# Will this change to a Trainium2 kernel pass its check?

The kernel runs 3 model parts in a row (gptneo, yuan, nllbd) on the 8 cores of one Trainium2 chip. It is written with Tile and Bass and kept as a source tree under src/, which a build step joins into one file. The check builds it, runs it in the instruction-level simulator with the race detector on, and compares the outputs with a reference. The source before the change passes.

## The change

~~~diff
--- a/src/common/consts.py
+++ b/src/common/consts.py
@@ -9,7 +9,7 @@
         self.mask = place("mask", [P, P], BF16, 768)
         self.ones = place("ones", [P, P], BF16, 1024)
         nc.vector.memset(self.ones[:], 1.0)
-        self.block = place("block", [P, 4], FP32, 2080)
+        self.block = place("block", [P, 8], FP32, 2080)
         self.minus_half = place("minus_half", [P, 1], FP32, 2048)
         self.spare = place("spare", [P, 1], FP32, 3136)
         nc.vector.memset(self.minus_half[:], -0.5)
@@ -20,5 +20,5 @@
         nc = env.nc
         nc.gpsimd.memset(self.mask[:], 0.0)
         nc.gpsimd.affine_select(out=self.mask[:], in_=self.mask[:], compare_op=ALU.is_ge, fill=MASKED, base=0, pattern=[[-1, P]], channel_multiplier=1)
-        nc.vector.tensor_reduce(out=self.block[:], in_=self.eye32[:].rearrange("p (c s) -> p c s", c=4), axis=AX.X, op=ALU.add)
+        nc.vector.tensor_reduce(out=self.block[:], in_=self.eye32[:].rearrange("p (c s) -> p c s", c=8), axis=AX.X, op=ALU.add)
 
--- a/src/gptneo/hand.py
+++ b/src/gptneo/hand.py
@@ -43,7 +43,7 @@
         turned = env.arena.bank(f"neo_out{h}", 6 + h, [P, CORES, P], BF16)
         for r in range(CORES):
             nc.tensor.transpose(turned[:, r, :], stream_block(gath, r, h), env.consts.eye[:])
-        evac.copy(nc, "act" if h else "dve", whole[:, h, :, :], turned[:])
+        evac.copy(nc, "act", whole[:, h, :, :], turned[:])
     return whole
 def store(env, whole):
     return env.nc.sync.dma_start(out=env.outs[0][:, :], in_=whole[:].rearrange("p h r n -> p (h r n)"))
--- a/src/nllbd/plan.py
+++ b/src/nllbd/plan.py
@@ -43,8 +43,8 @@
     PLAN[f"x_{b}"] = ([P, P], FP32, "act", 26 * KB + 512 + i * 1024)
     PLAN[f"base_{b}"] = ([P, P], FP32, "act", 27 * KB + i * 1024)
     PLAN[f"base16_{b}"] = ([P, P], BF16, "act", 29 * KB + 512 + i * 256)
-    PLAN[f"small_{b}"] = ([P, 16], FP32, "act", 30 * KB + 256 + i * 128)
-    PLAN[f"bias_{b}"] = ([P, COLUMNS[b] // P], FP32, "act", 30 * KB + 320 + i * 128)
+    PLAN[f"small_{b}"] = ([P, 16], FP32, "vectors", 3584 + i * 128)
+    PLAN[f"bias_{b}"] = ([P, COLUMNS[b] // P], FP32, "vectors", 3648 + i * 128)
 PLAN["mean_a"] = ([P, COLUMNS["a"]], BF16, "keys", 62 * KB)
 PLAN["mean_c"] = ([P, COLUMNS["c"]], BF16, "keys", 63 * KB + 512)
 PLAN["mean_m"] = ([P, COLUMNS["m"]], BF16, "act", 24 * KB + 512)
--- a/src/schedule.py
+++ b/src/schedule.py
@@ -20,7 +20,7 @@
 from src.yuan import keys, rope, scores, soft, values
 from src.yuan import project as yuan_project
 from src.yuan import weights as yuan_weights
-from src.yuan.config import HEADS, KEY_PIECES, PIECES, STAGES
+from src.yuan.config import HEADS, KEY_PIECES, OCTS, PIECES, STAGES
 from src.yuan.plan import PLAN as YUAN
 ALL = {ENGINE.SP, ENGINE.PE, ENGINE.Activation, ENGINE.DVE, ENGINE.Pool}
 def run(tc, ins, outs):
@@ -58,7 +58,7 @@
     trig = rope.angles(env, yuan, second)
     output_bias = weights.residual_biases(env, nllbd, second)
     yuan_project.fold_gain(env, second, qkv, 0, 16)
-    env.warm.spin(84)
+    env.warm.spin(50)
     small = yuan("small")
     by_head, turned = [], 0
     def turn(n):
@@ -71,7 +71,7 @@
             turned += 1
             if len(stages) < KEY_PIECES:
                 stages.append(yuan_weights.load_keys(env, yuan, len(stages)))
-    own, gath = neo_hand.settle(env, neo, got, second, parts)
+    own, gath = own_gath = neo_hand.settle(env, neo, got, second, parts)
     turn(9)
     banks = yuan_project.banks(env)
     rstd = yuan_project.scale(env, gath, small)
@@ -93,16 +93,14 @@
     weights.load(env, nllbd, tiles, "w_a", "wo")
     own_scores = soft.own_scores(env, yuan, q, k, small)
     p, diag = soft.weights(env, yuan, scores.by_sequence(env, yuan, raw), own_scores, small)
-    pz = soft.turn(env, yuan, p)
+    spread, pz = soft.turn(env, p), yuan("pz")
+    soft.spread(env, pz, spread, 0, OCTS // 4)
+    soft.spread(env, pz, spread, OCTS // 4, OCTS)
     mix = values.bank(env)
     for g in range(PIECES):
         values.piece(env, mix, vals[g], pz, g)
         if g == 0:
             values.new_position(env, mix, v_new, diag)
-        if g == PIECES // 2:
-            whole = neo_hand.output(env, neo, gath)
-        if g >= PIECES - 4:
-            env.warm.spin(2)
     mixT = values.finish(env, yuan, mix)
     part = yuan_hand.project(env, yuan, mixT, wo, 0)
     got = yuan_hand.scatter(env, yuan, part, 0)
@@ -114,7 +112,8 @@
     yuan_hand.settle(env, got, own, mine, 0)
     gath = yuan_gath = yuan_hand.announce(env, yuan, got, own, mine)
     center.subtract(env, mid, mean)
-    env.warm.spin(18)
+    whole = neo_hand.output(env, neo, own_gath[1])
+    env.warm.spin(6)
     raw = attend.banks(env, "a", P)
     attend.masks(env, raw, env.consts.mask[:])
     out = project.product(env, gath, mid, "a", (0, 1, 4))
@@ -135,11 +134,12 @@
     memT = nllbd("memT")
     for i in range(SB):
         memory.turn(env, nllbd, tiles, i, memT)
+    kcT = memory.keys(env, nllbd, tiles, memT, second.col("nllbd_b_ck"))
     mid = center.gains(env, nllbd, second, tiles, "c")
     x, gath = hand.settle(env, nllbd, got, base, "a")
     mean, bias = fold("c", mid)
     center.subtract(env, mid, mean)
-    kcT = memory.keys(env, nllbd, tiles, memT, second.col("nllbd_b_ck"))
+    vc = memory.values(env, nllbd, tiles, memT)
     out = project.product(env, gath, mid, "c", (0,))
     small, arrived = project.scale(env, nllbd, gath, "c")
     base = hand.base(env, nllbd, x[:], output_bias["c"], "c")
@@ -150,7 +150,7 @@
     raw = attend.banks(env, "c", SB * P)
     attend.scores(env, raw, qT, kcT)
     p = attend.soft(env, nllbd, raw, small, "c")
-    vc = memory.values(env, nllbd, tiles, memT)
+    env.warm.spin(6)
     mixT = attend.mixed(env, nllbd, p, [vc[:, i, :] for i in range(SB)], second.col("nllbd_b_cv"), "c")
     part = hand.project(env, nllbd, "c", lambda n: [(mixT[:], tiles["wco"][:, n * 512 : (n + 1) * 512])])
     got = hand.scatter(env, nllbd, part, "c")
--- a/src/yuan/config.py
+++ b/src/yuan/config.py
@@ -20,11 +20,12 @@
 KEY_PIECES = HEADS * PAST // POSITIONS
 STAGES = 8
 PASSING, SHORT = 7, 1024
-RUN = 4
-BLOCKS = 4
+RUN = 8
+SEQUENCES = 4
+BLOCKS = SEQUENCES * HEADS
 ROWS = P // BLOCKS
-QUADS = P * HEADS // BLOCKS
-PIECE = 4
-PIECES = QUADS // PIECE
+OCTS = P // SEQUENCES
+PIECE = 2
+PIECES = OCTS // PIECE
 QKV_PIECE = 4
 
--- a/src/yuan/plan.py
+++ b/src/yuan/plan.py
@@ -1,6 +1,6 @@
 from src.common.arena import KB
 from src.common.kinds import BF16, CORES, FP32, P
-from src.yuan.config import BLOCKS, E, HE, HEADS, KD, KEY_PIECES, PAST, PIECE, PIECES, POSITIONS, QKV_PIECE, QUADS, RUN, STAGES
+from src.yuan.config import BLOCKS, E, HE, HEADS, KD, KEY_PIECES, PAST, PIECE, PIECES, POSITIONS, QKV_PIECE, OCTS, RUN, STAGES
 PLAN = {
     "cos": ([P, 64], FP32, "const", 2368),
     "sin": ([P, 64], FP32, "const", 2624),
@@ -13,7 +13,7 @@
     "qT": ([P, P, HEADS], BF16, "act", 5 * KB + 512),
     "scores": ([P, HEADS, P], FP32, "act", 6 * KB),
     "p": ([P, HEADS, PAST], BF16, "act", 7 * KB),
-    "pz": ([P, QUADS, RUN, BLOCKS], BF16, "act", 8 * KB + 512),
+    "pz": ([P, OCTS, RUN, BLOCKS], BF16, "act", 20 * KB),
     "diag": ([P, HEADS, P], BF16, "act", 10 * KB + 512),
     "mixT": ([P, HEADS, P], BF16, "act", 11 * KB),
     "small": ([P, 32], FP32, "act", 11 * KB + 512),
--- a/src/yuan/soft.py
+++ b/src/yuan/soft.py
@@ -1,6 +1,6 @@
 from src.common.kinds import ACT, ALU, AX, BF16, P
 from src.common.softmax import exponentials, normalise, row_shift
-from src.yuan.config import BLOCKS, HEADS, QUADS, ROWS, RUN, SCALE
+from src.yuan.config import HEADS, ROWS, RUN, SCALE, SEQUENCES
 def own_scores(env, place, q, k, small):
     mine, scratch = small[:, 2:4], place("scratch")
     for h in range(HEADS):
@@ -26,18 +26,20 @@
     for h in range(HEADS):
         nc.gpsimd.tensor_scalar(out=diag[:, h, :], in0=env.consts.eye32[:], scalar1=mine[:, h : h + 1], scalar2=None, op0=ALU.mult)
     return p, diag
-def turn(env, place, p):
-    pz = place("pz")
+def turn(env, p):
     turned = env.arena.bank("yuan_p_turned", 4, [P, RUN, P], BF16)
     runs = p[:].rearrange("b h (s j) -> b j (h s)", j=RUN)
-    for j in range(RUN):
-        for u in range(2):
-            env.nc.tensor.transpose(turned[u * P // 2 : (u + 1) * P // 2, j, :], runs[:, j, :], env.consts.eye[:])
-    rows = turned[:].rearrange("p j (q u) -> p q j u", u=2)
-    for u in range(2):
-        wide = rows[:, :, :, u].unsqueeze(3).to_broadcast([P, QUADS, RUN, HEADS])
-        mine = env.consts.block[:, u * HEADS : (u + 1) * HEADS].unsqueeze(1).unsqueeze(1).to_broadcast([P, QUADS, RUN, HEADS])
-        env.nc.vector.tensor_tensor(out=pz[:, :, :, u * HEADS : (u + 1) * HEADS], in0=wide, in1=mine, op=ALU.mult)
-    assert BLOCKS * ROWS == P
-    return pz
+    rows = HEADS * ROWS
+    for u in range(SEQUENCES):
+        for j in range(RUN):
+            env.nc.tensor.transpose(turned[u * rows : (u + 1) * rows, j, :], runs[:, j, :], env.consts.eye[:])
+    return turned
+def spread(env, pz, turned, first, last):
+    n = last - first
+    rows = turned[:].rearrange("p j (q u) -> p q j u", u=SEQUENCES)
+    for u in range(SEQUENCES):
+        cut = slice(u * HEADS, (u + 1) * HEADS)
+        wide = rows[:, first:last, :, u].unsqueeze(3).to_broadcast([P, n, RUN, HEADS])
+        mine = env.consts.block[:, cut].unsqueeze(1).unsqueeze(1).to_broadcast([P, n, RUN, HEADS])
+        env.nc.vector.tensor_tensor(out=pz[:, first:last, :, cut], in0=wide, in1=mine, op=ALU.mult)
 
--- a/src/yuan/values.py
+++ b/src/yuan/values.py
@@ -6,11 +6,11 @@
 def piece(env, mix, vals, pz, g):
     out = mix[:].rearrange("p b h -> p (b h)")
     for q in range(PIECE):
-        quad = g * PIECE + q
+        at = g * PIECE + q
         for j in range(RUN):
             first = g == 0 and q == 0 and j == 0
             last = g == PIECES - 1 and q == PIECE - 1 and j == RUN - 1
-            env.nc.tensor.matmul(out[:, quad * BLOCKS : (quad + 1) * BLOCKS], lhsT=vals[:, q, j, :], rhs=pz[:, quad, j, :], start=first, stop=last, skip_group_check=True)
+            env.nc.tensor.matmul(out[:, at * BLOCKS : (at + 1) * BLOCKS], lhsT=vals[:, q, j, :], rhs=pz[:, at, j, :], start=first, stop=last, skip_group_check=True)
 def new_position(env, mix, v_new, diag):
     for h in range(HEADS):
         env.nc.tensor.matmul(mix[:, :, h], lhsT=v_new[:, h, :], rhs=diag[:, h, :], start=False, stop=False, skip_group_check=True)
--- a/src/yuan/weights.py
+++ b/src/yuan/weights.py
@@ -1,5 +1,5 @@
 from src.common.kinds import P
-from src.yuan.config import HEADS, KD, PAST, PASSING, PIECE, POSITIONS, QKV_PIECE, RUN, SHORT
+from src.yuan.config import HEADS, KD, PAST, PASSING, PIECE, POSITIONS, QKV_PIECE, RUN, SEQUENCES, SHORT
 def load_qkv(env, place):
     chunks = []
     for i in range(KD // QKV_PIECE):
@@ -20,7 +20,8 @@
     return env.stream.load(tile, (tile[:], src), run=SHORT if g < PASSING else None)
 def load_values(env, place, g):
     tile = place(f"vals{g}")
-    src = env.ins["yuan_v_past"][g * PIECE * 2 : (g + 1) * PIECE * 2]
-    src = src.rearrange("(q u) h (s j) e -> (u h s) q (j e)", u=2, j=RUN)
+    n = PIECE * SEQUENCES
+    src = env.ins["yuan_v_past"][g * n : (g + 1) * n]
+    src = src.rearrange("(q u) h (s j) e -> (u h s) q (j e)", u=SEQUENCES, j=RUN)
     return env.stream.load(tile, (tile[:].rearrange("p q j e -> p q (j e)"), src))
 
~~~

## Review

The diff moves the tile pz to offset 20 KB of the region act, moves small_ and bias_ of nllbd to the region vectors, and widens block from 4 to 8 columns at 2080 of const. Which plan entries over the whole of src/ name the region act or vectors, and at which offsets do they lie?

~~~text
$ grep -rnE '"(act|vectors)"' src
src/gptneo/down.py:13:        evac.copy(nc, "act" if n % 2 else "dve", part[:, first : first + 4, half * P : (half + 1) * P], banks[n][:])
src/gptneo/norm.py:27:            evac.affine(nc, "dve" if j % 2 else "act", hT[:, k, :], turned[:, j, :], gain, bias)
src/gptneo/hand.py:46:        evac.copy(nc, "act" if h else "dve", whole[:, h, :, :], turned[:])
src/gptneo/plan.py:5:    "x": ([P, D], BF16, "act", 0),
src/gptneo/plan.py:6:    "xn": ([P, D], BF16, "act", 4 * KB),
src/gptneo/plan.py:7:    "hT": ([P, KD, P], BF16, "act", 8 * KB),
src/gptneo/plan.py:8:    "hidT": ([P, KU, P], BF16, "act", 12 * KB),
src/gptneo/plan.py:9:    "part": ([P, CORES, OWN], BF16, "act", 14 * KB),
src/gptneo/plan.py:10:    "got": ([P, CORES, OWN], BF16, "act", 18 * KB),
src/gptneo/plan.py:11:    "xown": ([P, 2, P], BF16, "act", 22 * KB),
src/gptneo/plan.py:12:    "pick": ([P, 2], BF16, "act", 22 * KB + 512),
src/gptneo/plan.py:13:    "own": ([P, 2, P], BF16, "act", 24 * KB),
src/gptneo/plan.py:14:    "square": ([P, OWN], FP32, "act", 24 * KB + 512),
src/gptneo/plan.py:15:    "msg": ([P, 129], FP32, "act", 25 * KB + 512),
src/gptneo/plan.py:16:    "gath": ([P, CORES, 129], FP32, "act", 26 * KB + 512),
src/gptneo/plan.py:17:    "whole": ([P, 2, CORES, P], BF16, "act", 30 * KB + 640),
src/gptneo/plan.py:18:    "stats": ([P, 4, 6], FP32, "act", 34 * KB + 640),
src/gptneo/plan.py:19:    "mv": ([P, 2], FP32, "act", 34 * KB + 736),
src/gptneo/plan.py:20:    "rstd": ([P, 1], FP32, "act", 34 * KB + 768),
src/gptneo/plan.py:21:    "shift": ([P, 1], FP32, "act", 34 * KB + 800),
src/nllbd/hand.py:18:        evac.copy(nc, "act" if n else "dve", part[:, n * 4 : (n + 1) * 4, :], y[:])
src/nllbd/hand.py:33:    evac.copy(env.nc, "act", msg[:, 0:64].bitcast(BF16), turned[:])
src/nllbd/project.py:21:        evac.scaled(env.nc, "act" if i % 2 else "dve", flat[:, i * n : (i + 1) * n], out[:], small[:, 2:3])
src/nllbd/plan.py:20:    "res": ([P, 3, P], FP32, "vectors", 2 * KB),
src/nllbd/plan.py:21:    "proj_a": ([P, 3, HE], BF16, "act", 0),
src/nllbd/plan.py:22:    "proj_c": ([P, 1, HE], BF16, "act", 768),
src/nllbd/plan.py:23:    "proj_m": ([P, KU, P], BF16, "act", 1 * KB),
src/nllbd/plan.py:24:    "qT_a": ([P, P], BF16, "act", 2 * KB),
src/nllbd/plan.py:25:    "kT_a": ([P, P], BF16, "act", 2 * KB + 256),
src/nllbd/plan.py:26:    "qT_c": ([P, P], BF16, "act", 2 * KB + 512),
src/nllbd/plan.py:27:    "p_a": ([P, 2, P], BF16, "act", 4 * KB),
src/nllbd/plan.py:28:    "p_c": ([P, 2, SOURCE], BF16, "act", 4 * KB + 512),
src/nllbd/plan.py:29:    "pT_a": ([P, 2, P], BF16, "act", 6 * KB),
src/nllbd/plan.py:30:    "pT_c": ([P, 2 * SB, P], BF16, "act", 6 * KB + 512),
src/nllbd/plan.py:31:    "mixT_a": ([P, P], BF16, "act", 8 * KB),
src/nllbd/plan.py:32:    "mixT_c": ([P, P], BF16, "act", 8 * KB + 256),
src/nllbd/plan.py:33:    "hidT": ([P, KU, P], BF16, "act", 9 * KB),
src/nllbd/plan.py:34:    "last": ([P, P], BF16, "act", 10 * KB),
src/nllbd/plan.py:43:    PLAN[f"x_{b}"] = ([P, P], FP32, "act", 26 * KB + 512 + i * 1024)
src/nllbd/plan.py:44:    PLAN[f"base_{b}"] = ([P, P], FP32, "act", 27 * KB + i * 1024)
(84 lines in all)
~~~

The grep listed, among the entries printed, neo gath at 26 KB + 512 of act with 8 x 129 FP32 (if CORES is 8), nllbd x_ at the same 26 KB + 512 and nllbd base_ at 27 KB; it stopped before the rest of nllbd/plan.py and before yuan/plan.py. The diff moves neo_hand.output, which reads gath. Which nllbd tiles does src/schedule.py place up to line 104, and where does it read gath?

~~~text
$ cat -n src/schedule.py | sed -n '26,104p'
26	def run(tc, ins, outs):
27	    with tc.sbuf_pool(name="arena", bufs=1) as sbuf, tc.psum_pool(name="banks", bufs=1) as psum:
28	        env = Env(tc, ins, outs, Arena(sbuf, psum))
29	        env.stream, env.exchange = Stream(env), Exchange(env)
30	        with tc.manual_schedule(engines=ALL):
31	            layers(env)
32	def layers(env):
33	    nc = env.nc
34	    neo, yuan, nllbd = (Placer(env.arena, name, plan) for name, plan in (("neo", NEO), ("yuan", YUAN), ("nllbd", NLLBD)))
35	    x = neo("x")
36	    env.stream.load(x, (x[:], env.ins["gptneo_x"][:, :]))
37	    first, second = Table(env, "first", 0, 5), Table(env, "second", 1024, 5)
38	    first.add("gptneo_g_m", "gptneo_b_m", "gptneo_b_up")
39	    second.add("gptneo_b_down", "yuan_g_a", "yuan_cos", "yuan_sin")
40	    for block in COLUMNS:
41	        second.add(f"nllbd_g_{block}", f"nllbd_b_{block}", *(f"nllbd_{b}" for b in BIASES[block]))
42	    second.add("nllbd_b_ck", "nllbd_b_cv", "nllbd_b_o", "nllbd_b_co", "nllbd_b_down")
43	    first.load()
44	    ups, downs = neo_weights.load_up(env, neo), neo_weights.load_down(env, neo, second.as_load())
45	    qkv = yuan_weights.load_qkv(env, yuan)
46	    env.consts, env.warm = Consts(env), Warm(env)
47	    pid = nc.gpsimd.partition_id()
48	    xn = neo_norm.scales(env, neo, x)
49	    first.turn(halves=False)
50	    hT = neo_norm.turn(env, neo, first, xn)
51	    env.consts.later(env)
52	    hidT = neo_up.run(env, neo, first, hT, ups)
53	    stages = [yuan_weights.load_keys(env, yuan, g) for g in range(STAGES)]
54	    part = neo_down.run(env, neo, hidT, downs)
55	    got = neo_hand.scatter(env, neo, part)
56	    second.turn()
57	    parts = neo_hand.own_parts(env, neo, x, second, pid)
58	    trig = rope.angles(env, yuan, second)
59	    output_bias = weights.residual_biases(env, nllbd, second)
60	    yuan_project.fold_gain(env, second, qkv, 0, 16)
61	    env.warm.spin(84)
62	    small = yuan("small")
63	    by_head, turned = [], 0
64	    def turn(n):
65	        nonlocal turned
66	        for _ in range(n):
67	            h = turned // (KEY_PIECES // HEADS)
68	            if h == len(by_head):
69	                by_head.append(yuan(f"keys{h}"))
70	            keys.turn(env, by_head[h], stages[turned], turned)
71	            turned += 1
72	            if len(stages) < KEY_PIECES:
73	                stages.append(yuan_weights.load_keys(env, yuan, len(stages)))
74	    own, gath = neo_hand.settle(env, neo, got, second, parts)
75	    turn(9)
76	    banks = yuan_project.banks(env)
77	    rstd = yuan_project.scale(env, gath, small)
78	    yuan_project.blocks(env, banks, gath, qkv, 0, 16)
79	    turn(2)
80	    held = rope.tiles(yuan)
81	    q = rope.rotate(env, held, banks[0], rstd, trig, 0)
82	    v_new = yuan_project.new_values(env, yuan, banks[1], rstd)
83	    turn(3)
84	    qT = rope.turn_queries(env, yuan, q)
85	    k = rope.rotate(env, held, banks[0], rstd, trig, 1)
86	    raw = scores.banks(env)
87	    scores.head(env, raw, by_head[0], qT, 0)
88	    turn(2)
89	    wo = yuan_weights.load_out(env, yuan)
90	    vals = [yuan_weights.load_values(env, yuan, g) for g in range(PIECES)]
91	    scores.head(env, raw, by_head[1], qT, 1)
92	    tiles = {}
93	    weights.load(env, nllbd, tiles, "w_a", "wo")
94	    own_scores = soft.own_scores(env, yuan, q, k, small)
95	    p, diag = soft.weights(env, yuan, scores.by_sequence(env, yuan, raw), own_scores, small)
96	    pz = soft.turn(env, yuan, p)
97	    mix = values.bank(env)
98	    for g in range(PIECES):
99	        values.piece(env, mix, vals[g], pz, g)
100	        if g == 0:
101	            values.new_position(env, mix, v_new, diag)
102	        if g == PIECES // 2:
103	            whole = neo_hand.output(env, neo, gath)
104	        if g >= PIECES - 4:
~~~

Lines 26 to 104 place no nllbd tile but those behind weights.load and residual_biases, and line 103 reads gath while the value pieces run. The rest of layers() in src/schedule.py follows. Which calls with the nllbd placer stand before, and which after, the line env.warm.spin(18), where the diff puts neo_hand.output(env, neo, own_gath[1])?

~~~text
$ cat -n src/schedule.py | sed -n '103,182p'
103	            whole = neo_hand.output(env, neo, gath)
104	        if g >= PIECES - 4:
105	            env.warm.spin(2)
106	    mixT = values.finish(env, yuan, mix)
107	    part = yuan_hand.project(env, yuan, mixT, wo, 0)
108	    got = yuan_hand.scatter(env, yuan, part, 0)
109	    mid = center.gains(env, nllbd, second, tiles, "a")
110	    part = yuan_hand.project(env, yuan, mixT, wo, 1)
111	    fold = lambda block, mid: (center.means(env, nllbd, mid, block), center.biases(env, nllbd, second, tiles, block))
112	    mean, bias = fold("a", mid)
113	    mine = yuan("own")
114	    yuan_hand.settle(env, got, own, mine, 0)
115	    gath = yuan_gath = yuan_hand.announce(env, yuan, got, own, mine)
116	    center.subtract(env, mid, mean)
117	    env.warm.spin(18)
118	    raw = attend.banks(env, "a", P)
119	    attend.masks(env, raw, env.consts.mask[:])
120	    out = project.product(env, gath, mid, "a", (0, 1, 4))
121	    small, arrived = project.scale(env, nllbd, gath, "a")
122	    rest = part
123	    base = hand.base(env, nllbd, mine[:, 0, :], output_bias["a"], "a")
124	    env.stream.hold(arrived)
125	    weights.load(env, nllbd, tiles, "mem", "wck", "wcv", "w_c")
126	    held = project.scaled(env, nllbd, out, small, "a")
127	    qT = attend.turn(env, nllbd, "qT_a", held[:, 0, :], bias[:, 0:1], 5, "dve")
128	    kT = attend.turn(env, nllbd, "kT_a", held[:, 1, :], bias[:, 1:2], 6, "act")
129	    attend.scores(env, raw, qT, kT, masked=True)
130	    p = attend.soft(env, nllbd, raw, small, "a")
131	    env.warm.spin(8)
132	    mixT = attend.mixed(env, nllbd, p, [held[:, 2, :]], bias[:, 2:3], "a")
133	    part = hand.project(env, nllbd, "a", lambda n: [(mixT[:], tiles["wo"][:, n * 512 : (n + 1) * 512])])
134	    got = hand.scatter(env, nllbd, part, "a")
135	    memT = nllbd("memT")
136	    for i in range(SB):
137	        memory.turn(env, nllbd, tiles, i, memT)
138	    mid = center.gains(env, nllbd, second, tiles, "c")
139	    x, gath = hand.settle(env, nllbd, got, base, "a")
140	    mean, bias = fold("c", mid)
141	    center.subtract(env, mid, mean)
142	    kcT = memory.keys(env, nllbd, tiles, memT, second.col("nllbd_b_ck"))
143	    out = project.product(env, gath, mid, "c", (0,))
144	    small, arrived = project.scale(env, nllbd, gath, "c")
145	    base = hand.base(env, nllbd, x[:], output_bias["c"], "c")
146	    env.stream.hold(arrived)
147	    weights.load(env, nllbd, tiles, "wco", "w_m", "down")
148	    held = project.scaled(env, nllbd, out, small, "c")
149	    qT = attend.turn(env, nllbd, "qT_c", held[:, 0, :], bias[:, 0:1], 4, "dve")
150	    raw = attend.banks(env, "c", SB * P)
151	    attend.scores(env, raw, qT, kcT)
152	    p = attend.soft(env, nllbd, raw, small, "c")
153	    vc = memory.values(env, nllbd, tiles, memT)
154	    mixT = attend.mixed(env, nllbd, p, [vc[:, i, :] for i in range(SB)], second.col("nllbd_b_cv"), "c")
155	    part = hand.project(env, nllbd, "c", lambda n: [(mixT[:], tiles["wco"][:, n * 512 : (n + 1) * 512])])
156	    got = hand.scatter(env, nllbd, part, "c")
157	    mid = center.gains(env, nllbd, second, tiles, "m")
158	    mean = center.means(env, nllbd, mid, "m")
159	    env.warm.spin(6)
160	    x, gath = hand.settle(env, nllbd, got, base, "c")
161	    bias = center.biases(env, nllbd, second, tiles, "m")
162	    center.subtract(env, mid, mean)
163	    env.warm.spin(14)
164	    out = project.product(env, gath, mid, "m", (0, 1))
165	    small, arrived = project.scale(env, nllbd, gath, "m")
166	    base = hand.base(env, nllbd, x[:], output_bias["m"], "m")
167	    late = yuan_hand.scatter(env, yuan, rest, 1)
168	    wait_for(env.tc, neo_hand.store(env, whole).ins, arrived, "out_0 leaves the DMA engines to the exchange")
169	    held = project.scaled(env, nllbd, out, small, "m")
170	    hidT = hidden.turn(env, nllbd, held, bias)
171	    part = hand.project(env, nllbd, "m", lambda n: [(hidT[:, c, :], tiles["down"][:, c, n * 512 : (n + 1) * 512]) for c in range(4)])
172	    got = hand.scatter(env, nllbd, part, "m")
173	    first = yuan_hand.output(env, yuan, yuan_gath)
174	    yuan_hand.settle(env, late, own, mine, 1)
175	    rest = yuan_hand.gather_rest(env, yuan, mine)
176	    yuan_hand.store(env, first, rest)
177	    env.warm.spin(10)
178	    hand.finish(env, nllbd, got, base)
~~~

Before line 117 stand residual_biases, weights.load, center.gains and fold; project.scale at line 121 and hand.base at 123 follow. Open: new owners inside gath before the moved output, the range at vectors + 3584, pz at 20 KB, block at const + 2080, PSUM banks 6 and 7, engine order. In src/nllbd/plan.py, which offsets and widths do the remaining entries have?

~~~text
$ cat -n src/nllbd/plan.py | sed -n '1,60p'
1	from src.common.arena import KB
2	from src.common.kinds import BF16, CORES, FP32, P
3	from src.nllbd.config import COLUMNS, D, HE, KD, KU, SB, SOURCE, UNITS
4	PLAN = {
5	    "w_a": ([P, KD, 3 * HE], BF16, "keys", 0),
6	    "wo": ([P, D], BF16, "keys", 6 * KB),
7	    "w_c": ([P, KD, HE], BF16, "keys", 8 * KB),
8	    "wco": ([P, D], BF16, "keys", 10 * KB),
9	    "wck": ([P, KD, HE], BF16, "keys", 12 * KB),
10	    "wcv": ([P, KD, HE], BF16, "keys", 14 * KB),
11	    "w_m": ([P, KD, UNITS], BF16, "keys", 16 * KB),
12	    "down": ([P, KU, D], BF16, "keys", 24 * KB),
13	    "mem": ([P, SB, D], BF16, "keys", 32 * KB),
14	    "memT": ([P, KD, SOURCE], BF16, "keys", 38 * KB),
15	    "kcT": ([P, SOURCE], BF16, "keys", 44 * KB),
16	    "vc": ([P, SB, HE], BF16, "keys", 44 * KB + 768),
17	    "mid_a": ([P, KD, 3 * HE], BF16, "keys", 46 * KB),
18	    "mid_c": ([P, KD, HE], BF16, "keys", 52 * KB),
19	    "mid_m": ([P, KD, UNITS], BF16, "keys", 54 * KB),
20	    "res": ([P, 3, P], FP32, "vectors", 2 * KB),
21	    "proj_a": ([P, 3, HE], BF16, "act", 0),
22	    "proj_c": ([P, 1, HE], BF16, "act", 768),
23	    "proj_m": ([P, KU, P], BF16, "act", 1 * KB),
24	    "qT_a": ([P, P], BF16, "act", 2 * KB),
25	    "kT_a": ([P, P], BF16, "act", 2 * KB + 256),
26	    "qT_c": ([P, P], BF16, "act", 2 * KB + 512),
27	    "p_a": ([P, 2, P], BF16, "act", 4 * KB),
28	    "p_c": ([P, 2, SOURCE], BF16, "act", 4 * KB + 512),
29	    "pT_a": ([P, 2, P], BF16, "act", 6 * KB),
30	    "pT_c": ([P, 2 * SB, P], BF16, "act", 6 * KB + 512),
31	    "mixT_a": ([P, P], BF16, "act", 8 * KB),
32	    "mixT_c": ([P, P], BF16, "act", 8 * KB + 256),
33	    "hidT": ([P, KU, P], BF16, "act", 9 * KB),
34	    "last": ([P, P], BF16, "act", 10 * KB),
35	    "every": ([P, CORES, P], BF16, "qkv", 20 * KB),
36	}
37	for i, b in enumerate("acm"):
38	    at = i * 6656
39	    PLAN[f"part_{b}"] = ([P, CORES, P], BF16, "qkv", at)
40	    PLAN[f"got_{b}"] = ([P, CORES, P], BF16, "qkv", at + 2048)
41	    PLAN[f"gath_{b}"] = ([P, CORES, 70], FP32, "qkv", at + 4096)
42	    PLAN[f"msg_{b}"] = ([P, 70], FP32, "qkv", at + 6336)
43	    PLAN[f"x_{b}"] = ([P, P], FP32, "act", 26 * KB + 512 + i * 1024)
44	    PLAN[f"base_{b}"] = ([P, P], FP32, "act", 27 * KB + i * 1024)
45	    PLAN[f"base16_{b}"] = ([P, P], BF16, "act", 29 * KB + 512 + i * 256)
46	    PLAN[f"small_{b}"] = ([P, 16], FP32, "act", 30 * KB + 256 + i * 128)
47	    PLAN[f"bias_{b}"] = ([P, COLUMNS[b] // P], FP32, "act", 30 * KB + 320 + i * 128)
48	PLAN["mean_a"] = ([P, COLUMNS["a"]], BF16, "keys", 62 * KB)
49	PLAN["mean_c"] = ([P, COLUMNS["c"]], BF16, "keys", 63 * KB + 512)
50	PLAN["mean_m"] = ([P, COLUMNS["m"]], BF16, "act", 24 * KB + 512)
~~~

In nllbd/plan.py x_a, base_a and base16_a lie inside gath, mean_m is at 24 KB + 512, and old bias_a at 30 KB + 320 also lay inside gath; new small_ begins at 3584, where res, 3 x 128 x 4 bytes from 2 KB, ends, and new bias_ at 3648. Which yuan tiles of src/yuan/plan.py lie in act from 20 KB to 24 KB, where the diff puts pz, or inside gath?

~~~text
$ cat -n src/yuan/plan.py | sed -n '1,60p'
1	from src.common.arena import KB
2	from src.common.kinds import BF16, CORES, FP32, P
3	from src.yuan.config import BLOCKS, E, HE, HEADS, KD, KEY_PIECES, PAST, PIECE, PIECES, POSITIONS, QKV_PIECE, QUADS, RUN, STAGES
4	PLAN = {
5	    "cos": ([P, 64], FP32, "const", 2368),
6	    "sin": ([P, 64], FP32, "const", 2624),
7	    "nsin": ([P, 64], FP32, "const", 2880),
8	    "wo": ([P, HEADS, 2048], BF16, "wo", 0),
9	    "rot_a": ([P, 4, E], FP32, "act", 0),
10	    "rot_b": ([P, 4, E], FP32, "act", 2 * KB),
11	    "qk": ([P, 4, E], BF16, "act", 4 * KB),
12	    "v_new": ([P, HEADS, E], BF16, "act", 5 * KB),
13	    "qT": ([P, P, HEADS], BF16, "act", 5 * KB + 512),
14	    "scores": ([P, HEADS, P], FP32, "act", 6 * KB),
15	    "p": ([P, HEADS, PAST], BF16, "act", 7 * KB),
16	    "pz": ([P, QUADS, RUN, BLOCKS], BF16, "act", 8 * KB + 512),
17	    "diag": ([P, HEADS, P], BF16, "act", 10 * KB + 512),
18	    "mixT": ([P, HEADS, P], BF16, "act", 11 * KB),
19	    "small": ([P, 32], FP32, "act", 11 * KB + 512),
20	    "scratch": ([P, E], FP32, "act", 2 * KB),
21	    "part0": ([P, CORES, P], BF16, "act", 12 * KB),
22	    "part1": ([P, CORES, P], BF16, "act", 14 * KB),
23	    "got0": ([P, CORES, P], BF16, "act", 16 * KB),
24	    "got1": ([P, CORES, P], BF16, "act", 18 * KB),
25	    "first": ([P, CORES, P], BF16, "act", 20 * KB),
26	    "rest": ([P, CORES, P], BF16, "act", 22 * KB),
27	    "own": ([P, 2, P], BF16, "act", 35 * KB + 512),
28	    "msg": ([P, 70], FP32, "act", 36 * KB),
29	    "gath": ([P, CORES, 70], FP32, "act", 36 * KB + 320),
30	}
31	for i in range(KD // QKV_PIECE):
32	    PLAN[f"qkv{i}"] = ([P, QKV_PIECE, 3, HE], BF16, "qkv", i * QKV_PIECE * 3 * HE * 2)
33	for h in range(HEADS):
34	    PLAN[f"keys{h}"] = ([P, P, PAST], BF16, "keys", h * 32 * KB)
35	for g in range(KEY_PIECES):
36	    PLAN[f"stage{g}"] = ([P, POSITIONS, E], BF16, "big", 32 * KB + g % STAGES * 4 * KB)
37	for g in range(PIECES):
38	    PLAN[f"vals{g}"] = ([P, PIECE, RUN, E], BF16, "big", g * 4 * KB)
~~~

In src/yuan/plan.py pz's new 20 to 24 KB meets the yuan tiles first and rest, and no entry there lies inside gath; by the first grep's offsets neo got, xown and pick lie there too. Which other src/ lines own bytes of const or vectors, and which PSUM banks are taken?

~~~text
$ grep -rnE '"const"|"vectors"|place\("|\.bank\(|def (place|bank|take|claim|own)|arena\.(tile|at|place|take)|tile_from|release' src
src/gptneo/down.py:6:    banks = [env.arena.bank(f"neo_y{n}", 2 + n, [P, 4, P]) for n in range(4)]
src/gptneo/down.py:10:    part = place("part")
src/gptneo/norm.py:7:    stats, mv, rstd, shift = place("stats"), place("mv"), place("rstd"), place("shift")
src/gptneo/norm.py:11:    xn = place("xn")
src/gptneo/norm.py:18:    hT = place("hT")
src/gptneo/norm.py:20:        turned = env.arena.bank(f"neo_turned{i}", 6 + i, [P, 8, P], BF16)
src/gptneo/hand.py:8:def own_parts(env, place, x, table, pid):
src/gptneo/hand.py:10:    xown, pick = place("xown"), place("pick")
src/gptneo/hand.py:17:    got = place("got")
src/gptneo/hand.py:23:    own, msg, square = place("own"), place("msg"), place("square")
src/gptneo/hand.py:24:    total = env.arena.bank("neo_total", 0, [P, HALVES, P])
src/gptneo/hand.py:25:    turned = env.arena.bank("neo_own_turned", 1, [P, HALVES, P])
src/gptneo/hand.py:37:    gath = place("gath")
src/gptneo/hand.py:41:    nc, whole = env.nc, place("whole")
src/gptneo/hand.py:43:        turned = env.arena.bank(f"neo_out{h}", 6 + h, [P, CORES, P], BF16)
src/gptneo/up.py:5:    banks = [env.arena.bank(f"neo_pre{i}", i, [P, 4, P], FP32) for i in range(2)]
src/gptneo/up.py:10:    hidT = place("hidT")
src/nllbd/hand.py:14:        y = env.arena.bank(f"nllbd_y_{block}{n}", n, [P, 4, P])
src/nllbd/hand.py:27:    total = env.arena.bank(f"nllbd_total_{block}", 2, [P, P])
src/nllbd/hand.py:31:    turned = env.arena.bank(f"nllbd_own_{block}", 3, [P, P])
src/nllbd/hand.py:37:    last, every = place("last"), place("every")
src/nllbd/hand.py:38:    total = env.arena.bank("nllbd_total_m", 2, [P, P])
src/nllbd/project.py:11:    outs = [env.arena.bank(f"nllbd_proj_{block}{i}", bank, [P, n]) for i, bank in enumerate(banks)]
src/nllbd/plan.py:20:    "res": ([P, 3, P], FP32, "vectors", 2 * KB),
src/nllbd/memory.py:5:    turned = env.arena.bank(f"nllbd_mem{i}", 6 + i % 2, [P, KD, P], BF16)
src/nllbd/memory.py:11:    raw = env.arena.bank("nllbd_kc", 6, [HE, SOURCE])
src/nllbd/memory.py:14:    out = place("kcT")
src/nllbd/memory.py:18:    raw = env.arena.bank("nllbd_vc", 7, [P, SB, HE])
src/nllbd/memory.py:22:    out = place("vc")
src/nllbd/weights.py:8:    out = place("res")
src/nllbd/weights.py:9:    raw = env.arena.bank("nllbd_res", 5, [P, 3, P])
src/nllbd/prepare.py:14:    banks = [env.arena.bank(f"nllbd_lift_{block}{i}", 6 + i, [P, n]) for i in range(2)]
src/nllbd/attend.py:6:    turned = env.arena.bank(f"nllbd_{name}_turned", bank, [P, P], BF16)
src/nllbd/attend.py:11:def banks(env, block, n):
src/nllbd/attend.py:12:    return env.arena.bank(f"nllbd_scores_{block}", 2, [P, HEADS, 512])[:, :, :n]
src/nllbd/attend.py:36:    mix = env.arena.bank(f"nllbd_mix_{block}", 5, [HE, P])
src/nllbd/attend.py:38:        turned = env.arena.bank(f"nllbd_pT_{block}{h}", 4 - 4 * h, [P, blocks, P], BF16)
src/nllbd/hidden.py:6:    hidT = place("hidT")
src/nllbd/hidden.py:8:        turned = env.arena.bank(f"nllbd_hid{i}", 2 + i, [P, KU // 2, P], BF16)
src/nllbd/center.py:12:    raw = env.arena.bank(f"nllbd_mean_{block}", 6, [P, n])
(95 lines in all)
~~~

The grep showed, up to its limit, that neo_out takes banks 6 + h, nllbd_mean_ and nllbd_kc bank 6, nllbd_vc bank 7; it stopped at 40 of 95 lines, so the arena and the other owners of const and vectors were not shown. In src/common/arena.py, which nllbd/plan.py imports, what does a placement assert, and how wide are const, vectors and act?

~~~text
$ cat -n src/common/arena.py | sed -n '1,75p'
1	from src.common.kinds import FP32, P, WIDTH
2	KB = 1024
3	REGIONS = {}
4	def _stack(sizes):
5	    at = 0
6	    for name, size in sizes:
7	        REGIONS[name] = (at, size)
8	        at += size
9	    return at
10	SBUF_BYTES = _stack(
11	    [
12	        ("const", 4 * KB),
13	        ("vectors", 4 * KB),
14	        ("big", 64 * KB),
15	        ("keys", 64 * KB),
16	        ("qkv", 24 * KB),
17	        ("wo", 8 * KB),
18	        ("act", 39 * KB),
19	    ]
20	)
21	BANK = 2 * KB
22	BANKS = 8
23	class Arena:
24	    def __init__(self, sbuf, psum):
25	        self.pools = (sbuf, psum)
26	    def tile(self, name, shape, dtype, region, offset=0):
27	        size = WIDTH[dtype]
28	        for n in shape[1:]:
29	            size *= n
30	        start, room = REGIONS[region]
31	        assert offset % 32 == 0 and offset + size <= room, f"{name}: {offset}+{size} bytes in {region} ({room})"
32	        return self.pools[0].tile(list(shape), dtype, name=name, tag=name, offset=start + offset)
33	    def bank(self, name, first, shape, dtype=FP32):
34	        size = WIDTH[dtype]
35	        for n in shape[1:]:
36	            size *= n
37	        assert shape[0] <= P and first * BANK + size <= BANKS * BANK, name
38	        return self.pools[1].tile(list(shape), dtype, name=name, tag=name, offset=first * BANK)
39	class Placer:
40	    def __init__(self, arena, prefix, plan):
41	        self.arena, self.prefix, self.plan = arena, prefix, plan
42	    def __call__(self, name, suffix=""):
43	        shape, dtype, region, offset = self.plan[name]
44	        return self.arena.tile(f"{self.prefix}_{name}{suffix}", shape, dtype, region, offset)
~~~

In src/common/arena.py Arena.tile asserts size against const 4 KB, vectors 4 KB and act 39 KB, refuses offsets off 32 bytes, and passes the offset to a pool tile. Open: who else owns const 2080 to 2112 and vectors from 3584, which bank the warm matmuls write, what moved spins do. Which lines in src/common place tiles or banks, and how is spin written?

~~~text
$ grep -rnE 'arena\.|place\(|def |offset|spin|matmul|stack\(' src/common
src/common/warm.py:4:    def __init__(self, env):
src/common/warm.py:6:        self.zeros = env.arena.tile("warm_zeros", [P, WIDTH], BF16, "const", 3200)
src/common/warm.py:9:    def spin(self, n, bank=7):
src/common/warm.py:11:        out = self.env.arena.bank(f"warm{self.count}", bank, [P, WIDTH])
src/common/warm.py:13:            self.env.nc.tensor.matmul(out[:], lhsT=self.env.consts.eye[:], rhs=self.zeros[:], start=True, stop=True, skip_group_check=True)
src/common/arena.py:4:def _stack(sizes):
src/common/arena.py:10:SBUF_BYTES = _stack(
src/common/arena.py:24:    def __init__(self, sbuf, psum):
src/common/arena.py:26:    def tile(self, name, shape, dtype, region, offset=0):
src/common/arena.py:31:        assert offset % 32 == 0 and offset + size <= room, f"{name}: {offset}+{size} bytes in {region} ({room})"
src/common/arena.py:32:        return self.pools[0].tile(list(shape), dtype, name=name, tag=name, offset=start + offset)
src/common/arena.py:33:    def bank(self, name, first, shape, dtype=FP32):
src/common/arena.py:38:        return self.pools[1].tile(list(shape), dtype, name=name, tag=name, offset=first * BANK)
src/common/arena.py:40:    def __init__(self, arena, prefix, plan):
src/common/arena.py:42:    def __call__(self, name, suffix=""):
src/common/arena.py:43:        shape, dtype, region, offset = self.plan[name]
src/common/arena.py:44:        return self.arena.tile(f"{self.prefix}_{name}{suffix}", shape, dtype, region, offset)
src/common/stream.py:4:    def __init__(self, env):
src/common/stream.py:8:    def load(self, tile, *pieces, run=None):
src/common/stream.py:11:    def hold(self, instruction):
src/common/stream.py:13:    def together(self, loads, side=None, run=None):
src/common/order.py:2:def wait_for(tc, later, earlier, why):
src/common/evac.py:2:def copy(nc, engine, out, in_):
src/common/evac.py:7:def scaled(nc, engine, out, in_, scale):
src/common/evac.py:12:def affine(nc, engine, out, in_, scale, bias):
src/common/evac.py:17:def shifted(nc, engine, out, in_, bias, relu=False):
src/common/consts.py:4:    def __init__(self, env):
src/common/consts.py:6:        place = lambda name, shape, dtype, offset: env.arena.tile(name, shape, dtype, "const", offset)
src/common/consts.py:7:        self.eye32 = place("eye32", [P, P], FP32, 0)
src/common/consts.py:8:        self.eye = place("eye", [P, P], BF16, 512)
src/common/consts.py:9:        self.mask = place("mask", [P, P], BF16, 768)
src/common/consts.py:10:        self.ones = place("ones", [P, P], BF16, 1024)
src/common/consts.py:12:        self.block = place("block", [P, 4], FP32, 2080)
src/common/consts.py:13:        self.minus_half = place("minus_half", [P, 1], FP32, 2048)
src/common/consts.py:14:        self.spare = place("spare", [P, 1], FP32, 3136)
src/common/consts.py:19:    def later(self, env):
src/common/vectors.py:4:    def __init__(self, env, name, offset, bank):
src/common/vectors.py:6:        place = lambda what, dtype, at: env.arena.tile(f"{name}_{what}", [P, P], dtype, "vectors", offset + at)
src/common/vectors.py:7:        self.rows, self.cols, self.cols16 = place("rows", BF16, 0), place("cols", FP32, 256), place("cols16", BF16, 768)
src/common/vectors.py:10:    def add(self, *names):
(70 lines in all)
~~~

The printed lines leave block alone up to cos at 2368, the tables at vectors 0 to 2048 and res to 3584; spin places a new tile in bank 7. Closed by these offsets: const and vectors. The diff's transposes write 32 PSUM partitions from 0, 32, 64 and 96, where the old ones wrote 64. What does lib/concourse check of the PE's base partition or tile position?

~~~text
$ grep -rnE 'tile_position|base_partition.*(32|64|96)|start_partition.*(32|64|96)|\b96\b' lib/concourse
(library or docs, not printed)
~~~

Among the hits of the lib grep stands no refusal of base 96, so that point stays open. From the offsets in nllbd/plan.py, anything inside gath placed by center.gains, means or biases before the moved output would take bytes that the moved read still needs. Which function in src/nllbd places which f-string tile or bank?

~~~text
$ grep -rnE '^def |place\(f|\.bank\(f.*(mean|lift|proj)' src/nllbd
src/nllbd/hand.py:5:def base(env, place, x, bias, block):
src/nllbd/hand.py:6:    out, out16 = place(f"base_{block}"), place(f"base16_{block}")
src/nllbd/hand.py:10:def project(env, place, block, pairs):
src/nllbd/hand.py:12:    part = place(f"part_{block}")
src/nllbd/hand.py:20:def scatter(env, place, part, block):
src/nllbd/hand.py:21:    got = place(f"got_{block}")
src/nllbd/hand.py:24:def settle(env, place, got, residual, block):
src/nllbd/hand.py:26:    x, msg, gath = place(f"x_{block}"), place(f"msg_{block}"), place(f"gath_{block}")
src/nllbd/hand.py:36:def finish(env, place, got, residual):
src/nllbd/project.py:6:def scale(env, place, gath, block):
src/nllbd/project.py:7:    small = place(f"small_{block}")
src/nllbd/project.py:9:def product(env, gath, mid, block, banks):
src/nllbd/project.py:11:    outs = [env.arena.bank(f"nllbd_proj_{block}{i}", bank, [P, n]) for i, bank in enumerate(banks)]
src/nllbd/project.py:16:def scaled(env, place, outs, small, block):
src/nllbd/project.py:17:    held = place(f"proj_{block}")
src/nllbd/memory.py:4:def turn(env, place, tiles, i, memT):
src/nllbd/memory.py:10:def keys(env, place, tiles, memT, bias):
src/nllbd/memory.py:17:def values(env, place, tiles, memT):
src/nllbd/weights.py:3:def rows(env, name):
src/nllbd/weights.py:5:def memory_rows(env, name):
src/nllbd/weights.py:7:def residual_biases(env, place, table):
src/nllbd/weights.py:14:def load(env, place, tiles, *names):
src/nllbd/prepare.py:5:def weights(tiles, block):
src/nllbd/prepare.py:10:def run(env, place, tiles, row, block):
src/nllbd/prepare.py:13:    mean, lift = place(f"mean_{block}"), place(f"bias_{block}")
src/nllbd/prepare.py:14:    banks = [env.arena.bank(f"nllbd_lift_{block}{i}", 6 + i, [P, n]) for i in range(2)]
src/nllbd/attend.py:5:def turn(env, place, name, in_, bias, bank, engine):
src/nllbd/attend.py:11:def banks(env, block, n):
src/nllbd/attend.py:13:def masks(env, raw, mask):
src/nllbd/attend.py:16:def scores(env, raw, qT, kT, masked=False):
src/nllbd/attend.py:20:def soft(env, place, raw, small, block):
src/nllbd/attend.py:23:    p = place(f"p_{block}")
src/nllbd/attend.py:32:def mixed(env, place, p, values, bias, block):
src/nllbd/attend.py:35:    pT = place(f"pT_{block}")
src/nllbd/attend.py:46:    mixT = place(f"mixT_{block}")
src/nllbd/hidden.py:4:def turn(env, place, held, bias):
src/nllbd/center.py:4:def gains(env, place, table, tiles, block):
src/nllbd/center.py:5:    out = place(f"mid_{block}")
src/nllbd/center.py:10:def means(env, place, scaled, block):
src/nllbd/center.py:12:    raw = env.arena.bank(f"nllbd_mean_{block}", 6, [P, n])
(44 lines in all)
~~~

By the printed part of the list, base_ and base16_ are placed in hand.base, x_ in hand.settle and small_ in project.scale, which line order puts after the moved output; bias_ is listed in prepare.py and the diff moves it out of act. Still open is the legality of 32-row transposes into PSUM base 96. What do the pages in docs say of base partitions and column groups?

~~~text
$ grep -rnE 'tile_position|column group|col(umn)? (tile|strip)|quadrant|(0, ?32, ?64|32/64/96|0/32/64)|[Bb]ase partition|start(ing)? partition' docs
(library or docs, not printed)
~~~

The docs hits, docs/trainium-docs/engines/01-tensor-engine.md lines 431 and 432 among them, take the column tile from the PSUM slice's start, 96 included, so that point closes. Still open are stale names after QUADS goes, other users of block's columns, yuan's PSUM banks beside the larger bank 4, and the placers of bias_ and mean_. Which lines in src/ hold these?

~~~text
$ grep -rnE 'QUADS|BLOCKS|\bROWS\b|\bRUN\b|consts\.block|place\(f"(bias|mean|base16)|bank\(f?"yuan|own_gath|SEQUENCES|place\("(pz|first|rest)|soft\.turn' src
src/nllbd/hand.py:6:    out, out16 = place(f"base_{block}"), place(f"base16_{block}")
src/nllbd/prepare.py:13:    mean, lift = place(f"mean_{block}"), place(f"bias_{block}")
src/nllbd/center.py:15:    out = place(f"mean_{block}")
src/nllbd/center.py:25:    out = place(f"bias_{block}")
src/schedule.py:96:    pz = soft.turn(env, yuan, p)
src/yuan/soft.py:3:from src.yuan.config import BLOCKS, HEADS, QUADS, ROWS, RUN, SCALE
src/yuan/soft.py:30:    pz = place("pz")
src/yuan/soft.py:31:    turned = env.arena.bank("yuan_p_turned", 4, [P, RUN, P], BF16)
src/yuan/soft.py:32:    runs = p[:].rearrange("b h (s j) -> b j (h s)", j=RUN)
src/yuan/soft.py:33:    for j in range(RUN):
src/yuan/soft.py:38:        wide = rows[:, :, :, u].unsqueeze(3).to_broadcast([P, QUADS, RUN, HEADS])
src/yuan/soft.py:39:        mine = env.consts.block[:, u * HEADS : (u + 1) * HEADS].unsqueeze(1).unsqueeze(1).to_broadcast([P, QUADS, RUN, HEADS])
src/yuan/soft.py:41:    assert BLOCKS * ROWS == P
src/yuan/config.py:23:RUN = 4
src/yuan/config.py:24:BLOCKS = 4
src/yuan/config.py:25:ROWS = P // BLOCKS
src/yuan/config.py:26:QUADS = P * HEADS // BLOCKS
src/yuan/config.py:28:PIECES = QUADS // PIECE
src/yuan/hand.py:10:        y = env.arena.bank(f"yuan_y{half}{n}", n, [P, 4, P])
src/yuan/hand.py:21:    total = env.arena.bank(f"yuan_total{half}", 2, [P, P])
src/yuan/hand.py:27:    turned = env.arena.bank("yuan_own_turned", 3, [P, P])
src/yuan/hand.py:33:    rest = place("rest")
src/yuan/hand.py:37:    out = place("first")
src/yuan/hand.py:38:    turned = env.arena.bank("yuan_out", 7, [P, CORES, P], BF16)
src/yuan/values.py:3:from src.yuan.config import BLOCKS, HEADS, PIECE, PIECES, RUN
src/yuan/values.py:5:    return env.arena.bank("yuan_mix", 5, [P, P, HEADS])
src/yuan/values.py:10:        for j in range(RUN):
src/yuan/values.py:12:            last = g == PIECES - 1 and q == PIECE - 1 and j == RUN - 1
src/yuan/values.py:13:            env.nc.tensor.matmul(out[:, quad * BLOCKS : (quad + 1) * BLOCKS], lhsT=vals[:, q, j, :], rhs=pz[:, quad, j, :], start=first, stop=last, skip_group_check=True)
src/yuan/project.py:6:BLOCKS = [(h, r) for h in range(2) for r in range(CORES)]
src/yuan/project.py:17:    return env.arena.bank("yuan_qk", 0, [P, 4, 2, 64]), env.arena.bank("yuan_v", 1, [P, HE])
src/yuan/project.py:21:        h, r = BLOCKS[i]
src/yuan/project.py:23:        begin, end = i == 0, i == len(BLOCKS) - 1
src/yuan/rope.py:7:    raw = env.arena.bank("yuan_angles", 4, [P, 2, 64])
src/yuan/rope.py:29:    turned = env.arena.bank("yuan_q_turned", 1, [P, HEADS, P], BF16)
src/yuan/plan.py:3:from src.yuan.config import BLOCKS, E, HE, HEADS, KD, KEY_PIECES, PAST, PIECE, PIECES, POSITIONS, QKV_PIECE, QUADS, RUN, STAGES
src/yuan/plan.py:16:    "pz": ([P, QUADS, RUN, BLOCKS], BF16, "act", 8 * KB + 512),
src/yuan/plan.py:38:    PLAN[f"vals{g}"] = ([P, PIECE, RUN, E], BF16, "big", g * 4 * KB)
src/yuan/weights.py:2:from src.yuan.config import HEADS, KD, PAST, PASSING, PIECE, POSITIONS, QKV_PIECE, RUN, SHORT
src/yuan/weights.py:24:    src = src.rearrange("(q u) h (s j) e -> (u h s) q (j e)", u=2, j=RUN)
(43 lines in all)
~~~

The grep showed QUADS only in config, plan and soft, which the diff edits; mean_ and bias_ placed in center.py lines 15 and 25; yuan_mix in bank 5, yuan_p_turned in bank 4. pz takes 32 x 8 x 8 x 2 = 4096 bytes and ends at 24 KB, where neo own begins. Unread: Tile's code for overlapping tiles and the bodies of center.py and memory.py. Does the changed kernel pass?

## Verdict

1. The change regroups yuan values into four sequences per matmul, moves pz, small_ and bias_, delays neo output, and advances memory keys and values.
2. Late read of gath: it holds 27136 to 31264 of act (8 cores). Line 112 makes bias_a before the new output; at its old 30 KB + 320 it would lie on bytes of gath. It now starts at vectors 3648, and small_a at 3584, past res (2048 + 1536) and the table second (1024 to 2048). x_a, base_a and base16_a come at lines 123 and 139, after the output. This weighs most and looks closed.
3. pz: 20 to 24 KB. By their names, neo got, xown and pick end before line 75; first and rest come at lines 173 to 175. Tile likely orders the handovers; its code was not read.
4. block: 2080 to 2112, before cos at 2368.
5. Banks: turned fills bank 4 (8 x 128 x 2 = 2048 bytes); mix is bank 5. neo_out takes 6 and 7, after means; the following spin takes 7. Keys take 6 before mean_c, values 7 before product. These waits likely point backwards in program order; the bodies of center.py and memory.py were not read.
6. Values: rows (u h s) are 4 x 2 x 16 = 128, block column u x 2 + h, matmul columns (b h): consistent. PSUM base 96 is allowed by 01-tensor-engine.md lines 431 and 432.
7. Still open: Tile's handover code. It is weighed as unlikely to fail.

Forecast: passes.

## The check

~~~text
tile_stack_gptneo_yuan_nllbd.py: 41 modules, 1230 lines
Relative error of output 0 in the simulator: 2.730e-03
Relative error of output 1 in the simulator: 4.072e-03
Relative error of output 2 in the simulator: 7.029e-03
1 passed
~~~

## What the pass rests on

The check passed, with relative errors 2.730e-03, 4.072e-03 and 7.029e-03, so the open point of tiles handed over at one offset did not fail. The safety seems to rest most on bias_a lying outside gath, which the moved output still reads. What do the docs on Tile say of a new tile over the bytes of one that is still read later?

~~~text
$ grep -rnE 'waiting for tile slot|overlapp?ing|potentially conflicting|uninitialized|offset=|stale|released? (when|after|at|by)' docs/trainium-docs/programming-models/02-tile.md
(library or docs, not printed)
~~~

Line 48 of 02-tile.md says of tiles placed with offset=, as the arena places them, that they may overlap and that Tile holds back the first write of one until any tile already written on shared bytes has been used for the last time. With bias_a back in act, its first write at line 110 of src/schedule.py would wait for reads of gath that come later. Which engine writes bias_a in src/nllbd/center.py, and after what?

~~~text
$ cat -n src/nllbd/center.py | sed -n '1,50p'
1	from src.common import evac
2	from src.common.kinds import ALU, CORES, P
3	from src.nllbd.config import BIASES, COLUMNS, D
4	def gains(env, place, table, tiles, block):
5	    out = place(f"mid_{block}")
6	    for r in range(CORES):
7	        gain = table.col(f"nllbd_g_{block}", r)
8	        env.nc.vector.tensor_scalar(out=out[:, r, :], in0=tiles[f"w_{block}"][:, r, :], scalar1=gain, scalar2=None, op0=ALU.mult)
9	    return out
10	def means(env, place, scaled, block):
11	    n = COLUMNS[block]
12	    raw = env.arena.bank(f"nllbd_mean_{block}", 6, [P, n])
13	    for r in range(CORES):
14	        env.nc.tensor.matmul(raw[:], lhsT=env.consts.ones[:], rhs=scaled[:, r, :], start=r == 0, stop=r == CORES - 1)
15	    out = place(f"mean_{block}")
16	    evac.scaled(env.nc, "act", out[:], raw[:], 1.0 / D)
17	    return out
18	def biases(env, place, table, tiles, block):
19	    nc = env.nc
20	    n = COLUMNS[block] // P
21	    raw = env.arena.bank(f"nllbd_bias_{block}", 7, [P, n])
22	    for i in range(n):
23	        for r in range(CORES):
24	            nc.tensor.matmul(raw[:, i : i + 1], lhsT=tiles[f"w_{block}"][:, r, i * P : (i + 1) * P], rhs=table.col16(f"nllbd_b_{block}", r), start=i == 0 and r == 0, stop=r == CORES - 1, skip_group_check=True)
25	    out = place(f"bias_{block}")
26	    own = table.col(f"nllbd_{BIASES[block][0]}", 0, n)
27	    nc.vector.tensor_tensor(out=out[:], in0=raw[:], in1=own, op=ALU.add)
28	    return out
29	def subtract(env, scaled, mean):
30	    wide = mean[:].unsqueeze(1).to_broadcast(list(scaled.shape))
31	    env.nc.vector.tensor_tensor(out=scaled[:], in0=scaled[:], in1=wide, op=ALU.subtract)
32	    return scaled
~~~

Line 27 of center.py writes bias_a on the vector engine after reading nllbd_bias_a in bank 7, which the diff's neo_out1 takes next at 6 + h with h of 1. A cycle would need neo_out1's transposes to read gath. What does output in src/gptneo/hand.py read, and on which engine?

~~~text
$ cat -n src/gptneo/hand.py | sed -n '20,50p'
20	def settle(env, place, got, table, parts):
21	    nc, eye = env.nc, env.consts.eye
22	    xown, pick = parts
23	    own, msg, square = place("own"), place("msg"), place("square")
24	    total = env.arena.bank("neo_total", 0, [P, HALVES, P])
25	    turned = env.arena.bank("neo_own_turned", 1, [P, HALVES, P])
26	    out = msg[:, 0:128].bitcast(BF16).rearrange("p (h n) -> p h n", h=HALVES)
27	    for h in range(HALVES):
28	        half, bias = got[:, :, h * P : (h + 1) * P], pick[:, h : h + 1].to_broadcast([P, P])
29	        rows_sum(env, total[:, h, :], half, [(eye[:], xown[:, h, :]), (bias, table.rows[:])], clears=h == 0)
30	    nc.vector.tensor_copy(out=own[:], in_=total[:])
31	    nc.scalar.activation(out=square[:], in_=flat(own), func=ACT.Square, accum_out=msg[:, 128:129])
32	    preload_exp(env)
33	    for h in range(HALVES):
34	        half, bias = got[:, :, h * P : (h + 1) * P], pick[:, h : h + 1].to_broadcast([P, P])
35	        columns_sum(env, turned[:, h, :], half, [(xown[:, h, :], eye[:]), (table.rows[:], bias)], clears=h == 0)
36	        evac.copy(nc, "dve", out[:, h, :], turned[:, h, :])
37	    gath = place("gath")
38	    env.exchange.gather(gath[:], msg[:])
39	    return own, gath
40	def output(env, place, gath):
41	    nc, whole = env.nc, place("whole")
42	    for h in range(HALVES):
43	        turned = env.arena.bank(f"neo_out{h}", 6 + h, [P, CORES, P], BF16)
44	        for r in range(CORES):
45	            nc.tensor.transpose(turned[:, r, :], stream_block(gath, r, h), env.consts.eye[:])
46	        evac.copy(nc, "act", whole[:, h, :, :], turned[:])
47	    return whole
48	def store(env, whole):
49	    return env.nc.sync.dma_start(out=env.outs[0][:, :], in_=whole[:].rearrange("p h r n -> p (h r n)"))
~~~

output in src/gptneo/hand.py transposes gath on the tensor engine at line 45, into bank 7 for h of 1. Old bias_a began at byte 30 x 1024 + 320 = 31040 of act; gath ends at 27136 + 8 x 129 x 4 = 31264, if CORES is 8. Does restoring only the place of bias_ turn the order into a cycle?

The new place of bias_ in vectors keeps bias_a off the bytes of neo gath, which the moved output still reads. Back at act 30 KB + 320, the vector engine's first write of bias_a (src/nllbd/center.py line 27) must wait for the last transpose that reads gath. The neo_out1 transposes need bank 7, which nllbd_bias_a holds until that same vector instruction has read it. Each then waits for the other, and Tile's scheduler should refuse the build with a deadlock.

~~~diff
--- a/src/nllbd/plan.py
+++ b/src/nllbd/plan.py
@@ -44,7 +44,7 @@
     PLAN[f"base_{b}"] = ([P, P], FP32, "act", 27 * KB + i * 1024)
     PLAN[f"base16_{b}"] = ([P, P], BF16, "act", 29 * KB + 512 + i * 256)
     PLAN[f"small_{b}"] = ([P, 16], FP32, "vectors", 3584 + i * 128)
-    PLAN[f"bias_{b}"] = ([P, COLUMNS[b] // P], FP32, "vectors", 3648 + i * 128)
+    PLAN[f"bias_{b}"] = ([P, COLUMNS[b] // P], FP32, "act", 30 * KB + 320 + i * 128)
 PLAN["mean_a"] = ([P, COLUMNS["a"]], BF16, "keys", 62 * KB)
 PLAN["mean_c"] = ([P, COLUMNS["c"]], BF16, "keys", 63 * KB + 512)
 PLAN["mean_m"] = ([P, COLUMNS["m"]], BF16, "act", 24 * KB + 512)
~~~

Likely a deadlock at the build: Tile's scheduler should report instructions or tile slots that wait for each other, with the write of nllbd_bias_a waiting for neo_gath's release; the simulator should not run.

~~~text
tile_stack_gptneo_yuan_nllbd.py: 41 modules, 1230 lines
E   concourse.bass_interp.DeadlockException: Deadlock detected!
E   Tile nllbd_bias_a_1846 (needed by I-1847, InstTensorTensor from src/nllbd/center.py:27) is waiting for a slot of tag 'nllbd_bias_a' (without tag= or offset=, a tile's tag is its name) of pool 'arena' (bufs=1); live tiles on the bytes of that tag's free slots: neo_gath_667.
E   Tile neo_out1_1891 (needed by I-1892, InstMatmult from src/gptneo/hand.py:45) is waiting for a slot of tag 'neo_out1' (without tag= or offset=, a tile's tag is its name) of pool 'banks' (bufs=1); live tiles on the bytes of that tag's free slots: nllbd_bias_a_1821.
E   If tiles on the same bytes must be live at the same time, give one of them other bytes, for example with offset= or a larger ring window.
Core 0 deadlocked waiting for tile slot nllbd_bias_a_1846 (space=SB, bytes=4096, tag=Some("nllbd_bias_a_arena_95")) in I-1847
Core 0 deadlocked waiting for tile slot neo_out1_1891 (space=PSUM, bytes=262144, tag=Some("neo_out1_banks_98")) in I-1892
(cores stuck: [0]; every core's waits and its program are in check.log)
1 failed
~~~

## Why

In src/schedule.py the change places neo_hand.output after fold("a", mid), so a read of neo gath is still to come when center.biases writes bias_a. In src/nllbd/plan.py bias_a leaves act, where it lay inside gath, for vectors at 3648; this version passed. With only bias_ put back, Tile's scheduler deadlocked at the build: the write of bias_a (center.py:27) waited for neo_gath's bytes, and neo_out1 (gptneo/hand.py:45), which reads gath, waited for the bank of the PSUM tile nllbd_bias_a, which that write reads. The runs do not isolate the shared bank or the other moves. To carry away: bias_a on gath's bytes held with gath's last read placed before its write; with that read placed after it, into the bank that the write reads, it deadlocked, and bias_a on other bytes held.

Read before the verdict: src/schedule.py:26-104, src/schedule.py:103-182, src/nllbd/plan.py:1-60, src/yuan/plan.py:1-60, src/common/arena.py:1-75.
